# Will this change to a Trainium2 kernel pass its check?

The kernel runs 3 model parts in a row (cnx2, whispe, mpt1b) on the 8 cores of one Trainium2 chip. It is written with Tile and Bass and kept as a source tree under src/, which a build step joins into one file. The check builds it, runs it in the instruction-level simulator with the race detector on, and compares the outputs with a reference. The source before the change passes.

## The change

~~~diff
--- a/src/common/root.py
+++ b/src/common/root.py
@@ -28,8 +28,7 @@
         first, tiles, _ = PARTS[name]
         for arm in self.g.tc.SwitchCoreId([mybir.EngineType.SP], n=128):
             if arm.logical % 8 == 0:
-                rows = lambda a: a.rearrange("(r two) c -> two r c", two=2)
-                self.g.nc.sync.dma_start(out=rows(out[first:first + 128 * tiles, :]), in_=rows(self.bufs[name][:, :]))
+                self.g.nc.sync.dma_start(out=out[first:first + 128 * tiles, :], in_=self.bufs[name][:, :])
     def gather(self, name, src):
         land, (_, tiles, starts) = self.g.t[f"land_{name}"], PARTS[name]
         for h in range(2):
--- a/src/mpt1b/scores.py
+++ b/src/mpt1b/scores.py
@@ -1,7 +1,7 @@
 from src.common import softmax
 from src.common.consts import ALU
 from src.mpt1b.config import PAST, PER, SCALE
-def scores(g, s, b_s, b_t):
+def scores(g, s, b_s, b_t, meanwhile):
     t, L, nc = g.t, g.lanes, g.nc
     pe, act, dve, pool = L.all
     S, T, P, D, mx, sm = (t[n] for n in ("S3", "T3", "P3", "D3", "mxT", "smT"))
@@ -16,6 +16,7 @@
         m = dve.mark(nc.vector.tensor_scalar(S[:, c], b_s[:, c], SCALE, t["bias3"][:, h:h + 1], ALU.mult, ALU.add))
     s.done(m, S, b_s, t["bias3"])
     nc.tensor.matmul(b_t[:, PAST:PAST + 1], t["prod3"][:], t["ones32"][:, 0:1], start=True, stop=True)
+    meanwhile()
     pe.wait(m)
     m = pe.mark(nc.tensor.transpose(b_t[:, :PAST], S[:], t["ident32"][:]))
     s.done(m, *caches, t["qT3"], t["prod3"], t["ones32"], t["ident32"], S, b_s, b_t)
--- a/src/schedule.py
+++ b/src/schedule.py
@@ -56,7 +56,7 @@
         mix3.clear_weights(g, s)
         grn.sizes(g, s, b[7], up(g, s))
     grn.send(g)
-    st.issue("load.wq", g.w3[:1] + g.wo2[:1])
+    st.issue("load.wq", g.w3[:1] + g.K[4:6])
     with L.section("cnx2.gap2") as s:
         for c in range(2):
             flip(g, s, c)
@@ -69,7 +69,7 @@
                 act_table(g, ACT.Exp)
             down1.down(g, s, c, ready)
         down1.send(g, c)
-    st.issue("load.K4", g.K[4:5], sent=[t["yp11"]])
+    st.issue("load.K6", g.K[6:7], sent=[t["yp11"]])
     with L.section("cnx2.owned") as s:
         down1.down(g, s, 3, only=0)
         m = merge(g, s, False, b[6])
@@ -86,10 +86,10 @@
         g.ex.gather(t["yA"][:, h, :], t["y0"][64 * h:64 * h + 16, :], "R i c -> S (R i) c")
     with L.section("whispe.gap") as s:
         down1.down(g, s, 3, only=1, ring="down1 rest")
-        for c in range(2, 5):
+        for c in range(2, 7):
             flip(g, s, c)
         fold3(g, s, "q")
-    st.issue("load.o2", g.wo2[1:] + g.K[5:6], sent=[t["hs2b"]])
+    st.issue("load.o2", g.wo2, sent=[t["hs2b"]])
     a = g.attention = Attention(g)
     with L.section("whispe.first") as s:
         m_q, m_k, m_v = qkv(g, s)
@@ -105,9 +105,8 @@
         a.keep(s, 0)
     a.send_first()
     g.root.collect("y0", t["y0"], 4)
-    down1.send(g, 3)
-    g.ex.known(*(t[n] for n in ("K3", "K4", "K5", "wqkv2", "wq3", "wo2a", "wo2b")))
-    st.issue("load.w3", g.mlp2 + g.K[6:7] + g.w3[1:2] + g.K[7:], sent=[t["mixA"]])
+    g.ex.known(*(t[n] for n in ("K3", "K4", "K5", "K6", "wqkv2", "wq3", "wo2a", "wo2b")))
+    st.issue("load.w3", g.mlp2 + g.w3[1:2] + g.K[7:], sent=[t["mixA"]])
 def first_rows(g):
     t, b, st, L, a = g.t, g.banks, g.stream, g.lanes, g.attention
     with L.section("whispe.attend") as s:
@@ -167,8 +166,8 @@
     t, b, st, L = g.t, g.banks, g.stream, g.lanes
     st.issue("load.wv", g.w3[2:], after=[t["rmix"]])
     with L.section("whispe.owned") as s:
-        for c in (5, 6):
-            flip(g, s, c, ring="late")
+        warm(g, s, 6, b[4], t["wdn2"])
+        fold3(g, s, "k")
         mlp_first.owned(g, s, b[0])
     mlp_first.send_owned(g)
     with L.section("whispe.normB") as s:
@@ -180,12 +179,11 @@
         to_channels(g, s, *to_mlp, chunks=(1,))
     for c in "ab":
         g.ex.gather(t["hm" + c][:], t["hsB" + c][:], "R p k c -> S p R k c")
+    down1.send(g, 3)
     with L.section("mpt1b.gap") as s:
-        fold3(g, s, "k")
         flip(g, s, 7, ring="late", dve_too=False)
-        merge(g, s, True, b[0])
-        warm(g, s, 3, b[4], t["wdn2"])
-    st.issue("load.V", load3.out_weights(g) + g.V, sent=[t["hsBb"]])
+        warm(g, s, 6, b[4], t["wdn2"])
+    st.issue("load.V", g.V + load3.out_weights(g), sent=[t["hsBa"]])
 def next_token(g):
     t, b, L = g.t, g.banks, g.lanes
     with L.section("mpt1b.queries") as s:
@@ -193,18 +191,15 @@
         m, _ = pair_norm(g, s, "_3", t["y1A"][:], t["z3"], t["y1A"], [m])
         m = qkv3.channels(g, s, b[1:3], [m])
         qkv3.queries(g, s, b[0], m)
-    g.root.collect("y0B", t["y0B"], 4)
     with L.section("mpt1b.scores") as s:
         m_v = fold3(g, s, "v")
         mlp.up(g, s, (b[4], b[5], b[7], b[3]))
-        m = scores(g, s, b[1], b[2])
+        m = scores(g, s, b[1], b[2], lambda: merge(g, s, True, b[6]))
+    g.root.collect("y0B", t["y0B"], 4)
     for c in range(3):
         with L.section(f"whispe.down{c}") as s:
             mlp.down(g, s, c)
         mlp.send(g, c)
-    g.stream.issue("gate.y0", [], sent=[t["yp22"]])
-    for n in ("y0", "y0B"):
-        g.root.store(n, g.outs[0])
     g.ex.known(*(t[f"V{c}"] for c in range(8)))
     with L.section("mpt1b.mix") as s:
         mix3.weights(g, s, b[0], b[2], (*m, qkv3.values(g, s, b[1], m_v)))
@@ -215,6 +210,9 @@
     with L.section("mpt1b.mix2") as s:
         mix3.total(g, s, b[6], mix3.cache(g, s, b[6], 1))
     mix3.send(g)
+    g.stream.issue("gate.y0", [], sent=[t["mix3"]])
+    for n in ("y0", "y0B"):
+        g.root.store(n, g.outs[0])
 def end(g):
     t, b, L = g.t, g.banks, g.lanes
     with L.section("whispe.total1") as s:
~~~

## Review

The old order has y0B collected after mpt1b.queries and merge(True, b[0]) after the late flip; the change moves merge into scores with b[6]. This look lists the files: which modules, by name, hold streams and memory placement?

~~~text
$ wc -l src/*
    1 src/NAME
  206 src/build.py
    8 src/cnx2/config.py
   49 src/cnx2/conv.py
   14 src/cnx2/down.py
    7 src/cnx2/fold.py
   44 src/cnx2/grn.py
   22 src/cnx2/load.py
   16 src/cnx2/merge.py
   29 src/cnx2/norm.py
   20 src/cnx2/plan.py
   25 src/cnx2/up.py
   34 src/common/arena.py
   50 src/common/consts.py
   23 src/common/exchange.py
   35 src/common/norm.py
   59 src/common/order.py
   22 src/common/partials.py
   39 src/common/root.py
   11 src/common/softmax.py
   27 src/common/stream.py
   41 src/common/transpose.py
    9 src/common/warm.py
   37 src/main.py
   19 src/mpt1b/cache.py
    5 src/mpt1b/config.py
   15 src/mpt1b/fold.py
   20 src/mpt1b/load.py
   46 src/mpt1b/mix.py
   29 src/mpt1b/out.py
   18 src/mpt1b/plan.py
   51 src/mpt1b/qkv.py
   31 src/mpt1b/scores.py
  231 src/schedule.py
   83 src/whispe/attend.py
   11 src/whispe/config.py
   23 src/whispe/load.py
   46 src/whispe/mlp.py
   49 src/whispe/mlp_first.py
   13 src/whispe/oproj.py
   27 src/whispe/plan.py
   30 src/whispe/qkv.py
 1575 total
~~~

This look reads src/common/stream.py: how does issue gate a load on sent and after, on which queue, and does one load wait for another?

~~~text
$ cat -n src/common/stream.py | sed -n '1,27p'
1	def by_columns(out, src):
2	    return [(out[:, k:k + 4, c:c + 256], src[:, k:k + 4, c:c + 256]) for k in range(0, out.shape[1], 4) for c in range(0, out.shape[2], 256)]
3	class Stream:
4	    DEPTH = 40
5	    def __init__(self, tc):
6	        self.tc, self.nc = tc, tc.nc
7	        self.ring = [tc.alloc_semaphore(f"load{i}") for i in range(self.DEPTH)]
8	        self.gate, self.next = tc.alloc_semaphore("gate"), 0
9	    def _slot(self):
10	        self.next += 1
11	        return self.ring[(self.next - 1) % self.DEPTH]
12	    def issue(self, name, loads, after=(), sent=(), queue=None):
13	        queue, table = queue or self.nc.sync, {}
14	        assert len(loads) <= self.DEPTH
15	        with self.tc.tile_critical(name=name, done=table):
16	            if after or sent:
17	                if after:
18	                    queue.keepalive_nop([queue.lower_ap(t[:]) for t in after])
19	                if sent:
20	                    queue.clobber_nop([queue.lower_ap(t[:]) for t in sent])
21	                queue.nop().then_inc(self.gate, 1)
22	                table[(self.gate, 1)] = [t[:] for t in (*after, *sent)]
23	            for tensor, parts in loads:
24	                slot = self._slot()
25	                for out, src in parts:
26	                    queue.dma_start(out=out, in_=src).then_inc(slot, 16)
27	                table[(slot, 16 * len(parts))] = [tensor[:]]
~~~

This look reads src/mpt1b/plan.py: in which regions and at which offsets do the K, V, kt and w3 tiles of the layer lie?

~~~text
$ cat -n src/mpt1b/plan.py | sed -n '1,18p'
1	from src.common.consts import BF, F32
2	from src.mpt1b.config import CHUNKS, PER
3	PLAN = {
4	    **{f"K{c}": ("ks", 4096 * c, [128, PER, 2, 128], BF) for c in range(CHUNKS)},
5	    **{f"V{c}": ("ks", 4096 * c, [128, PER, 2, 128], BF) for c in range(CHUNKS)},
6	    **{f"KT{c}": ("kt", 4096 * c, [128, PER, 2, 2, 64], BF) for c in range(CHUNKS)},
7	    "wq3": ("wa", 0, [128, 16, 256], BF), "wk3": ("wa", 8192, [128, 16, 256], BF), "wv3": ("d", 0, [128, 16, 256], BF),
8	    "wo3": ("yr", 0, [128, 16, 2, 128], BF),
9	    "rmix3": ("h1", 8192, [128, 8, 128], BF), "ry2": ("hd", 0, [128, 8, 128], BF),
10	    "z3": ("s1", 0, [128, 512], BF),
11	    "h3a": ("s1", 1024, [128, 4, 64], BF), "h3b": ("s1", 1536, [128, 4, 64], BF),
12	    "qT3": ("s1", 3072, [128, 128], BF), "prod3": ("s1", 3328, [128, 128], F32), "vT3": ("s1", 3840, [128, 128], F32),
13	    "S3": ("s1", 4352, [128, 128], F32), "T3": ("wb", 0, [128, 129], F32), "P3": ("wb", 544, [128, 128], BF),
14	    "D3": ("wb", 800, [128, 128], BF), "mix3": ("wb", 1056, [128, 128], BF), "pT3": ("s1", 11584, [128, 2, 64, 2], BF),
15	    "o3": ("wb", 1312, [128, 128], BF), "y1r": ("wb", 2048, [128, 1024], BF), "y2": ("s1", 8992, [128, 1024], BF),
16	    "rows3": ("const", 7424, [16, 128], BF), "mxT": ("s1", 11520, [128, 1], F32), "smT": ("s1", 11552, [128, 1], F32),
17	}
18	ARRIVALS = ("rmix3", "ry2")
~~~

This look reads src/whispe/plan.py: which tiles of whispe share regions and offsets with the tiles of mpt1b?

~~~text
$ cat -n src/whispe/plan.py | sed -n '1,27p'
1	from src.common.consts import BF, F32
2	from src.common.norm import stats_plan
3	from src.whispe.config import CHUNKS
4	PLAN = {
5	    "wqkv2": ("wb", 0, [128, 3, 8, 128], BF), "wo2a": ("wb", 6144, [128, 4, 1024], BF), "wo2b": ("wb", 14336, [128, 4, 1024], BF),
6	    "wup2": ("wb", 22528, [128, 8, 512], BF), "wdn2": ("wb", 30720, [128, 4, 1024], BF),
7	    **{f"{n}2{c}": ("wb", at + 2048 * tiles[0], [128, len(tiles), 1024], BF) for n, at in (("yp", 6144), ("yr", 14336)) for c, tiles in enumerate(CHUNKS)},
8	    "h2a": ("h1", 0, [128, 8, 4, 64], BF), "h2b": ("h1", 4096, [128, 8, 4, 64], BF),
9	    "hma": ("h1", 0, [128, 8, 4, 64], BF), "hmb": ("h1", 4096, [128, 8, 4, 64], BF),
10	    "yA": ("h1", 8192, [128, 2, 512], BF), "rmixA": ("h1", 10240, [128, 8, 64], BF), "rmix": ("h1", 11264, [128, 8, 64], BF),
11	    "rypAa": ("hd", 4096, [128, 256], BF), "rypAb": ("hd", 4608, [128, 256], BF), "rsA": ("hd", 5120, [128, 512], BF),
12	    "hid2": ("d", 8192, [128, 4, 512], BF),
13	    "rows2": ("s1", 12288, [48, 128], BF),
14	    "z2": ("s2", 2048, [128, 512], BF), "zA": ("s2", 3072, [128, 512], BF), "zB": ("s2", 2048, [128, 512], BF),
15	    "hs2a": ("s2", 4096, [128, 4, 64], BF), "hs2b": ("s2", 4608, [128, 4, 64], BF),
16	    "qT": ("s2", 5120, [128, 512], BF), "kT": ("s2", 6144, [128, 512], BF), "v2": ("s2", 7168, [128, 4, 128], BF),
17	    **{f"Pw{i}": ("s2", at, [128, 512], BF) for i, at in enumerate((8192, 9216, 19072, 20096))},
18	    "PT0": ("s2", 10240, [128, 4, 128], BF), "PT1": ("s2", 11264, [128, 4, 128], BF),
19	    "mixA": ("s2", 12288, [128, 64], BF), "mixT": ("s2", 12416, [128, 8, 4, 16], BF), "x2A": ("s2", 13440, [128, 512], F32),
20	    "hAa": ("s2", 15488, [128, 4, 64], BF), "hAb": ("s2", 16000, [128, 4, 64], BF), "hidA": ("s2", 16512, [128, 4, 64], BF),
21	    "ypAa": ("s2", 17024, [128, 256], BF), "ypAb": ("s2", 17536, [128, 256], BF), "sA": ("s2", 3072, [16, 512], BF), "y1A": ("s2", 18048, [128, 512], BF),
22	    "x2B": ("s2", 19072, [128, 512], F32), "hsBa": ("s2", 21120, [128, 4, 64], BF), "hsBb": ("s2", 21632, [128, 4, 64], BF),
23	    "y10": ("s2", 22144, [128, 512], BF), "y11": ("s2", 2048, [128, 512], BF),
24	    **{n: (*where, F32) for n, where in stats_plan(("_2", "_A", "_3", "_B"), "s2", 23168).items()},
25	    **{f"{n}{2 * r + i}": (region, at + 64 * j + 32 * i, [128, 1], F32) for r, (region, at) in enumerate((("s2", 23680), ("s1", 12160))) for j, n in enumerate(("mx", "sm")) for i in range(2)},
26	}
27	ARRIVALS = ("h2a", "h2b", "hma", "hmb", "yA", "rmixA", "rmix", "rypAa", "rypAb", "rsA", "yr20", "yr21", "yr22")
~~~

This look reads src/cnx2/plan.py: in which regions and at which offsets do the tiles of cnx2 lie?

~~~text
$ cat -n src/cnx2/plan.py | sed -n '1,20p'
1	from src.cnx2.config import CHUNKS, OWN, ROWS
2	from src.common.consts import BF, F32
3	PLAN = {
4	    "wup1a": ("wa", 0, [128, 4, 512], BF), "wup1b": ("wa", 4096, [128, 4, 512], BF), "wdn1": ("wa", 8192, [128, 4, 1024], BF),
5	    "xw": ("hd", 0, [124, 1024], BF), "hid1": ("hd", 2048, [128, 4, 768], BF),
6	    "diag": ("d", 0, [128, 56, 128], BF),
7	    **{f"{n}1{c}": (region, 2048 * tiles[0], [128, len(tiles), 1024], BF) for n, region in (("yp", "d"), ("yr", "yr")) for c, tiles in enumerate(CHUNKS)},
8	    **{f"h1{c}": ("h1", 4096 * c, [128, 8, 8, ROWS], BF) for c in range(OWN // ROWS)},
9	    "xT0": ("s1", 0, [128, 4, 102], BF), "xT1": ("s1", 832, [128, 4, 102], BF), "z1": ("s1", 1664, [96, 1024], BF),
10	    "hs1": ("s1", 3712, [128, OWN // ROWS, 8, ROWS], BF),
11	    "xr1": ("s1", 5248, [96, 1024], BF), "ls1": ("s1", 7296, [128, 1024], BF),
12	    "rows1": ("s1", 9344, [72, 128], BF), "move": ("s1", 9600, [128, 102], BF), "move32": ("s1", 11040, [128, 102], F32),
13	    "junk1": ("s1", 9856, [128, 256], BF),
14	    "st1": ("s1", 10624, [96, 2, 6], F32), "mv1": ("s1", 10688, [96, 2], F32), "rs1": ("s1", 10720, [96, 1], F32),
15	    "nm1": ("s1", 10752, [96, 1], F32), "sq1": ("s1", 12096, [128, 12], F32), "size1": ("s1", 10816, [128, 4], F32),
16	    "part1": ("s1", 10848, [128, 1], F32), "allp1": ("s1", 10880, [128, 1], F32), "mine1": ("s1", 9856 + 512, [1, 1], F32), "tot1": ("s1", 10912, [128, 4], F32),
17	    "inv1": ("s1", 10944, [128, 1], F32), "sc1": ("s1", 10976, [128, 4], F32), "gs1": ("s1", 11008, [128, 4], F32),
18	    "y0": ("s2", 0, [128, 512], BF), "y0B": ("s2", 1024, [64, 512], BF),
19	}
20	ARRIVALS = (*(f"h1{c}" for c in range(OWN // ROWS)), "allp1", "yr10", "yr11", "yr12", "yr13")
~~~

The plans show wo3 at yr 0, yp1 and wv3 in d, and V over K in ks. Merge now runs after load.V is issued. This look reads src/cnx2/merge.py: which yr1 tiles, bank and output does merge(True) touch?

~~~text
$ cat -n src/cnx2/merge.py | sed -n '1,16p'
1	from src.cnx2.config import CHUNKS
2	from src.common.partials import add_terms
3	def merge(g, s, rest, bank):
4	    t, L, nc = g.t, g.lanes, g.nc
5	    rows, at, chunks = (32, 64, (3,)) if rest else (64, 0, (0, 1, 2))
6	    x = t["xr1"]
7	    terms = [(lambda h: t["ident"][:96, at:at + rows], lambda h, cols: x[:, cols]), (lambda h: t["pick"][:, 0, :rows], lambda h, cols: t["brows"][:, cols])]
8	    for c in chunks:
9	        for n, tile in enumerate(CHUNKS[c]):
10	            terms.append((lambda h, k=tile: t["sel"][:, k, :rows], lambda h, cols, c=c, n=n: t[f"yr1{c}"][:, n, cols]))
11	    used = [x] + [t[n] for n in ("ident", "pick", "brows", "sel")] + [t[f"yr1{c}"] for c in chunks]
12	    m = add_terms(g, s, bank, [slice(rows * h, rows * h + rows) for h in range(2)], terms, used)
13	    if rest:
14	        L.act.wait(m)
15	        s.done(L.act.mark(nc.scalar.copy(t["y0B"][:], bank[:64, :])), bank, t["y0B"])
16	    return m
~~~

Tile sizes in yr and d depend on CHUNKS of the configs. This look greps all of src/ for CHUNKS and the counting constants: how do the chunks divide the yr, d and wb regions?

~~~text
$ grep -rnE '^(CHUNKS|OWN|ROWS|PER|PAST|SCALE|COL_|N_COLS|KV|CACHE)[A-Z_, ]* *=|CHUNKS' src
src/mpt1b/config.py:1:SCALE = 0.088388348
src/mpt1b/config.py:2:PAST = 128
src/mpt1b/config.py:3:CHUNKS = 8
src/mpt1b/config.py:4:PER = 64 // CHUNKS
src/mpt1b/plan.py:2:from src.mpt1b.config import CHUNKS, PER
src/mpt1b/plan.py:4:    **{f"K{c}": ("ks", 4096 * c, [128, PER, 2, 128], BF) for c in range(CHUNKS)},
src/mpt1b/plan.py:5:    **{f"V{c}": ("ks", 4096 * c, [128, PER, 2, 128], BF) for c in range(CHUNKS)},
src/mpt1b/plan.py:6:    **{f"KT{c}": ("kt", 4096 * c, [128, PER, 2, 2, 64], BF) for c in range(CHUNKS)},
src/mpt1b/load.py:2:from src.mpt1b.config import CHUNKS, OUT_COLS, PER
src/mpt1b/load.py:7:    for c in range(CHUNKS):
src/cnx2/down.py:1:from src.cnx2.config import CHUNKS
src/cnx2/down.py:5:    for n, tile in enumerate(CHUNKS[c]):
src/cnx2/config.py:4:OWN = 96
src/cnx2/config.py:6:ROWS = 32
src/cnx2/config.py:7:CHUNKS = ((0, 1), (2,), (3,), (4, 5))
src/cnx2/config.py:8:COL_TAPS, COL_GAIN, COL_BIAS = 0, 56, 64
src/cnx2/merge.py:1:from src.cnx2.config import CHUNKS
src/cnx2/merge.py:9:        for n, tile in enumerate(CHUNKS[c]):
src/cnx2/plan.py:1:from src.cnx2.config import CHUNKS, OWN, ROWS
src/cnx2/plan.py:7:    **{f"{n}1{c}": (region, 2048 * tiles[0], [128, len(tiles), 1024], BF) for n, region in (("yp", "d"), ("yr", "yr")) for c, tiles in enumerate(CHUNKS)},
src/whispe/config.py:1:SCALE = 0.125
src/whispe/config.py:3:CHUNKS = ((0, 1), (2,), (3,))
src/whispe/config.py:4:COL_GA, COL_BA, COL_GM, COL_BM, COL_Q, COL_K, COL_V, COL_UP = 0, 8, 16, 24, 32, 33, 34, 35
src/whispe/config.py:6:N_COLS = 47
src/whispe/mlp.py:4:from src.whispe.config import CHUNKS, COL_UP, ROW_DOWN, tile_of
src/whispe/mlp.py:27:    for n, tile in enumerate(CHUNKS[c]):
src/whispe/mlp.py:43:        for n, tile in enumerate(CHUNKS[c]):
src/whispe/plan.py:3:from src.whispe.config import CHUNKS
src/whispe/plan.py:7:    **{f"{n}2{c}": ("wb", at + 2048 * tiles[0], [128, len(tiles), 1024], BF) for n, at in (("yp", 6144), ("yr", 14336)) for c, tiles in enumerate(CHUNKS)},
~~~

This look greps src/cnx2/down.py with every line, asking: which tiles and rings does down use, and which tile does the moved down1.send(g, 3) write into?

~~~text
$ grep -rnE . src/cnx2/down.py
1:from src.cnx2.config import CHUNKS
2:from src.common.partials import tile_sums
3:def down(g, s, c, ready=None, only=None, ring="down1"):
4:    t, pe = g.t, g.lanes.pe
5:    for n, tile in enumerate(CHUNKS[c]):
6:        if only is not None and n != only:
7:            continue
8:        if ready:
9:            pe.wait(*ready[tile])
10:        hid, at = t["hid1"], 128 * tile
11:        m = tile_sums(g, s, lambda k: hid[:, k, at:at + 128], t["wdn1"], g.rings[ring], (t[f"yp1{c}"], n))
12:        s.done(m, hid, t["wdn1"])
13:def send(g, c):
14:    g.ex.scatter(g.t[f"yr1{c}"][:], g.t[f"yp1{c}"][:], "R (S i) t c -> S (R i) t c", sizes={"i": 16})
~~~

Hazards: yp13 shares d 8192 with hid2 and its send moves later; merge reads xr1 later; K4 to K6 and KT5, KT6 are written earlier; load slots wrap at 40. The change passes merge as meanwhile into scores. This look reads src/mpt1b/scores.py: on which engines and after which marks would the merge stand, and is its bank distinct?

~~~text
$ cat -n src/mpt1b/scores.py | sed -n '1,31p'
1	from src.common import softmax
2	from src.common.consts import ALU
3	from src.mpt1b.config import PAST, PER, SCALE
4	def scores(g, s, b_s, b_t):
5	    t, L, nc = g.t, g.lanes, g.nc
6	    pe, act, dve, pool = L.all
7	    S, T, P, D, mx, sm = (t[n] for n in ("S3", "T3", "P3", "D3", "mxT", "smT"))
8	    caches = [t[f"KT{c}"] for c in range(8)]
9	    for h in range(2):
10	        for b in range(64):
11	            c = h * 64 + b
12	            m = nc.tensor.matmul(b_s[:, c:c + 1], caches[b // PER][:, b % PER, h, :, :].rearrange("p q s -> p (q s)"), t["qT3"][:, c:c + 1], start=True, stop=True)
13	    dve.wait(pe.mark(m))
14	    for h in range(2):
15	        c = slice(h * 64, h * 64 + 64)
16	        m = dve.mark(nc.vector.tensor_scalar(S[:, c], b_s[:, c], SCALE, t["bias3"][:, h:h + 1], ALU.mult, ALU.add))
17	    s.done(m, S, b_s, t["bias3"])
18	    nc.tensor.matmul(b_t[:, PAST:PAST + 1], t["prod3"][:], t["ones32"][:, 0:1], start=True, stop=True)
19	    pe.wait(m)
20	    m = pe.mark(nc.tensor.transpose(b_t[:, :PAST], S[:], t["ident32"][:]))
21	    s.done(m, *caches, t["qT3"], t["prod3"], t["ones32"], t["ident32"], S, b_s, b_t)
22	    m = softmax.largest(g, mx, b_t[:, :PAST + 1], m)
23	    s.done(m, mx, b_t)
24	    m = softmax.exponentials(g, T, b_t[:, :PAST + 1], mx, sm, m)
25	    s.done(m, T, mx, sm, b_t)
26	    softmax.inverse(g, sm, m)
27	    m_w = dve.mark(nc.vector.tensor_scalar_mul(P[:], T[:, :PAST], sm[:, 0:1]))
28	    m_d = dve.mark(nc.vector.tensor_scalar(D[:], t["ident"][:], T[:, PAST:PAST + 1], sm[:, 0:1], ALU.mult, ALU.mult))
29	    s.done(m_w, P)
30	    s.done(m_d, D, T, sm, t["ident"])
31	    return m_w, m_d
~~~

This look asks docs what tile_critical and its done table require of a semaphore used again, as the gate is.

~~~text
$ grep -rnE 'tile_critical|clobber_nop|keepalive_nop|block_collective|semaphore.*(reus|clear|reset)|acquire_for_writing' docs
(library or docs, not printed)
~~~

This look reads src/whispe/mlp.py: which banks does up use, and when is hid2 written relative to the moved yp13 send?

~~~text
$ cat -n src/whispe/mlp.py | sed -n '1,46p'
1	from src.common.consts import ACT, ALU
2	from src.common.partials import add_terms, tile_sums
3	from src.common.warm import act_table
4	from src.whispe.config import CHUNKS, COL_UP, ROW_DOWN, tile_of
5	def up_term(g, m, kk, bank):
6	    t = g.t
7	    return g.nc.tensor.matmul(bank[:], t["wup2"][:, tile_of(kk), 128 * m:128 * m + 128], t["hm" + "ab"[kk // 4]][:, :, kk % 4, :], start=(kk == 0), stop=(kk == 7))
8	def up(g, s, banks):
9	    for m, bank in enumerate(banks):
10	        for kk in range(4):
11	            up_term(g, m, kk, bank)
12	    for m, bank in enumerate(banks):
13	        for kk in range(4, 8):
14	            mm = up_term(g, m, kk, bank)
15	        gelu(g, s, m, bank, g.lanes.pe.mark(mm))
16	    act_table(g, ACT.Exp)
17	def gelu(g, s, m, bank, mm):
18	    t, L, nc = g.t, g.lanes, g.nc
19	    s.done(mm, t["wup2"], t["hma"], t["hmb"], bank)
20	    L.act.wait(mm)
21	    out, src = t["hid2"][:, m, :].rearrange("p (m r i) -> p r m i", r=8, i=16), bank[:].rearrange("p (r m i) -> p r m i", r=8, i=16)
22	    m_a = L.act.mark(nc.scalar.activation(out, src, ACT.Gelu_apprx_tanh, bias=t["cols2"][:, COL_UP + m:COL_UP + m + 1]))
23	    s.done(m_a, t["hid2"], t["cols2"], bank)
24	def down(g, s, c, *after):
25	    t = g.t
26	    g.lanes.pe.wait(*after)
27	    for n, tile in enumerate(CHUNKS[c]):
28	        m = tile_sums(g, s, lambda k: t["hid2"][:, k, tile * 128:(tile + 1) * 128], t["wdn2"], g.rings["down2"], (t[f"yp2{c}"], n))
29	    s.done(m, t["hid2"], t["wdn2"])
30	def send(g, c):
31	    t = g.t
32	    g.ex.scatter(t[f"yr2{c}"][:], t[f"yp2{c}"][:], "R (S i) t c -> S (R i) t c", sizes={"i": 16})
33	def total(g, s, half, bank):
34	    t, L, nc = g.t, g.lanes, g.nc
35	    rows = slice(32 * half, 32 * half + 32)
36	    places = [slice(64 * h + 32 * half, 64 * h + 32 * half + 32) for h in range(2)]
37	    bias = (lambda h: t["pick"][:, ROW_DOWN, :32], lambda h, cols: t["brows"][:, cols])
38	    if half == 0:
39	        add_terms(g, s, bank, [slice(64 * h + 32, 64 * h + 64) for h in range(2)], [bias], [t["pick"], t["brows"]])
40	    terms, arrived = [bias], []
41	    for c in ((0,), (1, 2))[half]:
42	        arrived.append(t[f"yr2{c}"])
43	        for n, tile in enumerate(CHUNKS[c]):
44	            terms.append((lambda h, k=tile: t["sel"][:, k, rows], lambda h, cols, a=arrived[-1], n=n: a[:, n, cols]))
45	    L.dve.wait(add_terms(g, s, bank, places, terms, [t["pick"], t["brows"], t["sel"], *arrived]))
46	    s.done(L.dve.mark(nc.vector.tensor_tensor(t[f"y1{half}"][:], bank[:], t["x2B"][:], ALU.add)), t[f"y1{half}"], t["x2B"], bank)
~~~

hid2 is written by mlp.up after the new yp13 send; mlp.up uses banks 3, 4, 5, 7, not 6. The docs grep pointed to 02-tile.md lines 118 to 180, which this look reads: when may two sections share one semaphore?

~~~text
$ cat -n docs/trainium-docs/programming-models/02-tile.md | sed -n '116,182p'
(library or docs, not printed)
~~~

The lines did not show what guards the source of a send. That leaves hid2 over yp13 (d 8192 to 12288) open; the other main hazards close on lines read, though conv, attend, mix, out, consts and warm were not read. Does the check find that overwrite or anything else?

## Verdict

1. The change loads K4 to K6 and flips KT5, KT6 earlier, sends yp13 later, runs merge(True) inside scores on b[6] and moves the root stores.
2. Load slots: stream.py has 40; each load lists its slot in the done table, and by 02-tile.md line 157 an increment of a listed semaphore made on this core is held back until the earlier section has reached its count, so renumbering does not mix counts.
3. wo3 covers yr 0 to 8192; yr13 starts at 4 x 2048 = 8192, so the late merge is clear of it. xr1 (s1 5248 to 7296) ends before y2 and begins after S3 ends at 4352 + 512 = 4864.
4. In scores, mlp.up takes b[4], b[5], b[7], b[3] and scores b[1], b[2]; merge.py line 15 lists b[6] at its ACT mark. pe.wait(m) keeps the DVE mark, so no cycle appears.
5. K6 waits for yp11, sent before whispe.gap. By line 153, with done=, Tile holds an instruction of a section until earlier work on that instruction's own tensors is through.
6. The weightiest risk: mlp.up writes hid2 over yp13, whose send now stands ahead. Alias ordering (line 154) and the sent gates suggest Tile likely waits for the source read, but no read line proves it. It stays open, weighed as likely safe.

Forecast: passes.

## The check

~~~text
tile_stack_cnx2_whispe_mpt1b.py: 40 modules, 1408 lines
Relative error of output 0 in the simulator: 2.859e-03
Relative error of output 1 in the simulator: 4.538e-03
Relative error of output 2 in the simulator: 5.964e-03
1 passed
~~~

## What the pass rests on

The run passed with relative errors below 6e-03, which does not show why; hid2 over yp13 stays unexplained. A candidate for removal is the free bank b[6] of merge beside mlp.up. This look asks lib/concourse how the race detector decides that two accesses are ordered.

~~~text
$ grep -rnE 'RaceCondition|[Hh]appens.before|vector clock|race detector' lib/concourse
(library or docs, not printed)
~~~

This look greps all lines of src/mpt1b/fold.py to ask whether fold3, which opens the section mpt1b.scores, gives PE any wait on the ACT lane that would order a bank reuse.

~~~text
$ grep -rnE . src/mpt1b/fold.py
1:from src.common.consts import ALU
2:def fold(g, s, n, alone=False, tiles=range(8)):
3:    t, L, nc = g.t, g.lanes, g.nc
4:    w, cols = t[f"w{n}3"], t["cols3"]
5:    for k in tiles:
6:        if alone:
7:            first = L.dve.mark(nc.vector.tensor_scalar_mul(w[:, k, :], w[:, k, :], cols[:, k:k + 1]))
8:        else:
9:            first = L.act.mark(nc.scalar.mul(w[:, k, :], w[:, k, :], cols[:, k:k + 1]))
10:        L.dve.wait(first)
11:        m = L.dve.mark(nc.vector.scalar_tensor_tensor(w[:, k, :], w[:, 8 + k, :], cols[:, 8 + k:9 + k], w[:, k, :], ALU.mult, ALU.add))
12:    s.done(m, w, cols)
13:    if not alone:
14:        s.done(first, w, cols)
15:    return m
~~~

This look prints the lines of src/schedule.py in the changed kernel that match scores(g, merge(, mlp.up, collect or mlp.down: on which line does merge(True) stand?

~~~text
$ grep -rnE 'scores\(g|merge\(|mlp\.up|collect|mlp\.down' src/schedule.py
75:        m = merge(g, s, False, b[6])
107:    g.root.collect("y0", t["y0"], 4)
196:        mlp.up(g, s, (b[4], b[5], b[7], b[3]))
197:        m = scores(g, s, b[1], b[2], lambda: merge(g, s, True, b[6]))
198:    g.root.collect("y0B", t["y0B"], 4)
201:            mlp.down(g, s, c)
~~~

The lines of the detector grep do not settle how an order is decided. The fold lines give DVE a wait on ACT and PE none, so line 197 is patched. With merge on b[3], read by the last gelu of mlp.up, does the run report a race?

In mpt1b.scores, PE writes the merge with no wait between mlp.up and merge on any line read, and by 02-tile.md line 118 Tile puts none between the instructions of one tile_critical body. Bank b[6] is what keeps these matmuls away from b[3], where ACT still reads the fourth mlp.up sum in gelu; that reader makes its mark, but PE does not wait for it. With b[3] in place of b[6], the merge's first start=True matmul can overwrite the sum before or during that read, so the race detector should report a RaceCondition between the PE write and the ACT read.

~~~diff
--- a/src/schedule.py
+++ b/src/schedule.py
@@ -194,7 +194,7 @@
     with L.section("mpt1b.scores") as s:
         m_v = fold3(g, s, "v")
         mlp.up(g, s, (b[4], b[5], b[7], b[3]))
-        m = scores(g, s, b[1], b[2], lambda: merge(g, s, True, b[6]))
+        m = scores(g, s, b[1], b[2], lambda: merge(g, s, True, b[3]))
     g.root.collect("y0B", t["y0B"], 4)
     for c in range(3):
         with L.section(f"whispe.down{c}") as s:
~~~

The build should succeed; the run should stop with a PsumBankConflict on bank3, between a PE matmul of merge (partials.py line 19) and the ACT activation of gelu (mlp.py line 22).

~~~text
tile_stack_cnx2_whispe_mpt1b.py: 40 modules, 1408 lines
E   concourse.bass_interp.WorkerRaceCondition: Worker process crashed during simulation: 1 (exit code 1), 2 (exit code 1), 3 (exit code 1), 4 (exit code 1), 5 (exit code 1), 6 (exit code 1), 7 (exit code 1), 8 (exit code 1)
E   Worker 1 raised bass_rust.PsumBankConflict: PSUM bank conflict (core 0): PE WRITE(bank3) and the earlier Activation READ(bank3) both use PSUM bank 3, partitions 0-31, and nothing orders them: the earlier instruction is Activation instruction #129 and engine PE is only synchronized with Activation instructions through #117. Two engines may not access one 2048-byte PSUM bank within the same 32-partition quadrant at the same time, reads included and whether or not their bytes overlap (here partitions 0-127 on Activation and 0-31 on PE): the bank is one single-ported RAM per partition and the hardware does not arbitrate. On trn2 the NEFF runs to completion and NRT reports TRAINIUM_NC_ERROR_TYPE_PSUM_COLLISION (NRT_EXEC_COMPLETED_WITH_ERR, code 1004), a colliding read can return corrupted data and a colliding Activation or DVE write is mostly dropped; measured for every pairing of a PE write, an Activation read or write and a DVE read or write in one block, clean across quadrants and across banks. Order the two with a semaphore wait, or put them on different banks. (neuron-cc's schedu
E   Prior Instruction I-2462 : ACT Activation wait:S[pe]>=103 out=[dt.bfloat16@timed_kernel/hid2_176_set+1536:[[2048, 128], [16, 8], [128, 4], [1, 16]]] in=[dt.float32@bank3_set:[[512, 128], [1, 512]], dt.float32@timed_kernel/cols2_106_set+38:[[48, 128], [1, 1]], 1, 0] func=ActivationFunctionType.Gelu_apprx_tanh  update:S[act]++1 layer=timed_kernel
E   Current Instruction I-2596 :  PE Matmult out=[dt.float32@bank3_set:[[512, 32], [1, 512]]] in=[dt.bfloat16@timed_kernel/xr1_134_set:[[1024, 96], [1, 512]], dt.bfloat16@timed_kernel/ident_94_set+64:[[128, 96], [1, 32]]] start_tensor_calc=True stop_tensor_calc=False tile_size=(128, 32) tile_position=(0, 0)  layer=timed_kernel
E   Prior READ AP: PhysicalAccessPattern(ap=[[512, 128], [1, 512]], offset=0, dtype=dt.float32, dynamic_ap_info=None, memref='bank3', memsetref='bank3_set', shape_register=None, bass_ap=None)
E   Current WRITE AP: PhysicalAccessPattern(ap=[[512, 32], [1, 512]], offset=0, dtype=dt.float32, dynamic_ap_info=None, memref='bank3', memsetref='bank3_set', shape_register=None, bass_ap=None)
E   Prior Instruction Traceback:
E     File "test_sim_stack_cnx2_whispe_mpt1b.py", line 1161, in test_tile_stack_cnx2_whispe_mpt1b
E       _rtest()
E     File "test_sim_stack_cnx2_whispe_mpt1b.py", line 867, in test_tile_stack_cnx2_whispe_mpt1b
E       _ret = tile_stack_cnx2_whispe_mpt1b_kernel(tc, ins, outs)
E     File "src/main.py:37, in tile_stack_cnx2_whispe_mpt1b_kernel
E       schedule__run(g)
E     File "src/schedule.py:28, in schedule__run
E       schedule__next_token(g)
E     File "src/schedule.py:196, in schedule__next_token
E       whispe_mlp__up(g, s, (b[4], b[5], b[7], b[3]))
E     File "src/whispe/mlp.py:15, in whispe_mlp__up
E       whispe_mlp__gelu(g, s, m, bank, g.lanes.pe.mark(mm))
E     File "src/whispe/mlp.py:22, in whispe_mlp__gelu
E       m_a = L.act.mark(nc.scalar.activation(out, src, common_consts__ACT.Gelu_apprx_tanh, bias=t["cols2"][:, whispe_config__COL_UP + m:whispe_config__COL_UP + m + 1]))
E   Current Instruction Traceback:
E     File "test_sim_stack_cnx2_whispe_mpt1b.py", line 1161, in test_tile_stack_cnx2_whispe_mpt1b
E       _rtest()
E     File "test_sim_stack_cnx2_whispe_mpt1b.py", line 867, in test_tile_stack_cnx2_whispe_mpt1b
E       _ret = tile_stack_cnx2_whispe_mpt1b_kernel(tc, ins, outs)
E     File "src/main.py:37, in tile_stack_cnx2_whispe_mpt1b_kernel
E       schedule__run(g)
E     File "src/schedule.py:28, in schedule__run
E       schedule__next_token(g)
E     File "src/schedule.py:197, in schedule__next_token
E       m = mpt1b_scores__scores(g, s, b[1], b[2], lambda: cnx2_merge__merge(g, s, True, b[3]))
E     File "src/mpt1b/scores.py:19, in mpt1b_scores__scores
E       meanwhile()
E     File "src/schedule.py:197, in <lambda>
E       m = mpt1b_scores__scores(g, s, b[1], b[2], lambda: cnx2_merge__merge(g, s, True, b[3]))
E     File "src/cnx2/merge.py:12, in cnx2_merge__merge
E       m = common_partials__add_terms(g, s, bank, [slice(rows * h, rows * h + rows) for h in range(2)], terms, used)
E     File "src/common/partials.py:19, in common_partials__add_terms
E       m = nc.tensor.matmul(bank[rows, :], lhs(h), rhs(h, slice(512 * h, 512 * h + 512)), start=(n == 0), stop=(n == len(terms) - 1))
E   (The other workers' errors are in this exception's `raised`, and on stderr.)
1 failed
~~~

## Why

The changed kernel passed, as forecast. In src/schedule.py line 197, merge(True) runs inside mpt1b.scores on b[6], while mlp.up uses b[4], b[5], b[7], b[3] and scores uses b[1], b[2]. With only that bank changed to b[3], the run stopped with PsumBankConflict: merge's PE matmul met gelu's ACT read of bank 3, instruction #129, while PE was synchronized with ACT only through #117. This isolates the bank choice; the moved loads, flips, fold3, yp13 send, y0B collect and root stores were not tried singly, and what guards yp13's source before mlp.up writes hid2 stays unshown. In these runs merge held on banks where the check reported no unordered access, and failed on bank 3, where nothing ordered gelu's read before merge's write.

Read before the verdict: src/common/stream.py:1-27, src/mpt1b/plan.py:1-18, src/whispe/plan.py:1-27, src/cnx2/plan.py:1-20, src/cnx2/merge.py:1-16, src/mpt1b/scores.py:1-31, src/whispe/mlp.py:1-46, docs/trainium-docs/programming-models/02-tile.md:116-182.
